# Will this change to a Trainium2 kernel pass its check?

The kernel runs 3 model parts in a row (f5, fnetb, gmlpl) on the 8 cores of one Trainium2 chip. It is written with Tile and Bass and kept as a source tree under src/, which a build step joins into one file. The check builds it, runs it in the instruction-level simulator with the race detector on, and compares the outputs with a reference. The source before the change passes.

## The change

~~~diff
--- a/src/f5/attention.py
+++ b/src/f5/attention.py
@@ -67,25 +67,28 @@
             last = nc.tensor.transpose(out[:, i * 128 : (i + 1) * 128], b.mix[:, 3 * half + i, :], self.consts.eye)
         s.wait(nc.vector, s.up("pe", last))
         self.line = s.up("dve", nc.vector.tensor_copy(b.mixT[:, half * HALF : (half + 1) * HALF], out))
-def attend(nc, arena, b, consts, s):
+def attend(nc, arena, b, consts, s, late):
     at = Attention(nc, arena, b, consts, s)
     ahead = iter([(n, i) for n in range(UNITS) for i in range(3)] + [None] * AHEAD)
     for _ in range(AHEAD):
         at.maximum(*next(ahead))
+    q, v = late(nc, arena, s, b)
     for n in range(UNITS):
         at.row(n)
         for i in range(3):
             at.weight(n, 2 * i)
             at.weight(n, 2 * i + 1)
             if n:
+                s.wait(nc.tensor, *((v,) if n == 1 and i == 0 else ()))
                 at.mix(n - 1, i)
             maximum = next(ahead)
             if maximum:
+                s.wait(nc.tensor, *(q if maximum == (2, 0) else ()))
                 at.maximum(*maximum)
     at.turn(0)
     for i in range(3):
         at.mix(UNITS - 1, i)
     at.turn(1)
     s.keep(b.q0[:, :], b.q1[:, :], b.k0[:, :], b.k1[:, :], b.v[:, :, :, :], b.pT[:, :, :, :], b.mix[:, :, :], b.mixT[:, :], b.negmax16[:, :], b.rsum[:, :, :],
-           consts.all[:, :], *arena.banks(*range(8)), by="pe act dve")
+           consts.all[:, :], *arena.banks(*range(8)), by="pe act dve pool")
 
--- a/src/f5/project.py
+++ b/src/f5/project.py
@@ -39,39 +39,33 @@
         for k in range(KD):
             last = nc.tensor.matmul(out[:, i * 128 : (i + 1) * 128], b.hT[:, k, a * 128 : (a + 1) * 128], b.wv[:, k, :], start=k == 0, stop=k == KD - 1)
     return s.up("pe", last)
-def keep_values(nc, arena, s, b, marks):
-    for g in range(2):
-        dst = b.v[:, 3 * g : 3 * g + 3, :, 0:E]
-        src = arena.bank(6 + g, 384).rearrange("p (i h e) -> p i h e", i=3, h=2)
-        bv = b.bv[:, :].rearrange("p (h e) -> p h e", h=2).unsqueeze(1).broadcast_to([128, 3, 2, E])
-        s.wait(nc.vector, marks[g])
-        last = s.up("dve", nc.vector.tensor_tensor(dst, src, bv, ALU.add))
-    return last
-def raw(nc, arena, s, b, cols, done):
-    return [s.up("act", activate(nc, arena, s, b, cols, part, h, done)) for part in range(2) for h in range(2)]
-def activate(nc, arena, s, b, cols, part, h, done):
+def keep_values(nc, arena, s, b, g, mark=None):
+    dst = b.v[:, 3 * g : 3 * g + 3, :, 0:E]
+    src = arena.bank(6 + g, 384).rearrange("p (i h e) -> p i h e", i=3, h=2)
+    bv = b.bv[:, :].rearrange("p (h e) -> p h e", h=2).unsqueeze(1).broadcast_to([128, 3, 2, E])
+    s.wait(nc.vector, mark)
+    return s.up("dve", nc.vector.tensor_tensor(dst, src, bv, ALU.add))
+def raw(nc, arena, s, b, cols, part, h, done):
     dst, bias = ((b.qraw, "b_q"), (b.kraw, "b_k"))[part]
     s.wait(nc.scalar, done[2 * part + h])
-    return nc.scalar.activation(dst[:, h * HALF : (h + 1) * HALF], arena.bank(2 * part + h, HALF), ACTF.Identity, bias=cols.col(bias), scale=1.0)
-def swap(nc, arena, s, b, consts, made, part, free):
-    src, done = (b.qraw, b.kraw)[part], []
-    for h in range(2):
-        s.wait(nc.tensor, made[2 * part + h], free[h])
-        out = arena.bank((4, 0)[part] + h, HALF)
-        done.append(s.up("pe", nc.tensor.matmul(out, consts.swap, src[:, h * HALF : (h + 1) * HALF], start=True, stop=True)))
-    return done
-def rotate(nc, arena, s, b, swapped, part):
+    ins = nc.scalar.activation(dst[:, h * HALF : (h + 1) * HALF], arena.bank(2 * part + h, HALF), ACTF.Identity, bias=cols.col(bias), scale=1.0)
+    return s.up("act", ins)
+def swap(nc, arena, s, b, consts, part, h, made, free=None):
+    src = (b.qraw, b.kraw)[part]
+    s.wait(nc.tensor, made, free)
+    return s.up("pe", nc.tensor.matmul(arena.bank((4, 2)[part] + h, HALF), consts.swap, src[:, h * HALF : (h + 1) * HALF], start=True, stop=True))
+def sine(nc, arena, s, b, part, h, mark):
+    tmp, at = (b.rot, b.rot2)[part], slice(h * HALF, (h + 1) * HALF)
+    s.wait(nc.vector, mark)
+    return s.up("dve", nc.vector.tensor_tensor(tmp[:, at], arena.bank((4, 2)[part] + h, HALF), b.sinT[:, at], ALU.mult))
+def rotated(nc, s, b, part, at, mark):
     src, tmp = ((b.qraw, b.rot), (b.kraw, b.rot2))[part]
-    for h in range(2):
-        at = slice(h * HALF, (h + 1) * HALF)
-        s.wait(nc.vector, swapped[h])
-        sine = s.up("dve", nc.vector.tensor_tensor(tmp[:, at], arena.bank((4, 0)[part] + h, HALF), b.sinT[:, at], ALU.mult))
-    turned = s.up("dve", nc.vector.tensor_tensor(src[:, :], src[:, :], b.cosT[:, :], ALU.mult))
+    turned = s.up("dve", nc.vector.tensor_tensor(src[:, at], src[:, at], b.cosT[:, at], ALU.mult))
     dsts = ((b.q0, b.q1), (b.k0, b.k1))[part]
     for engine in (nc.vector, nc.gpsimd):
-        s.wait(engine, sine, turned)
-    s.up("dve", nc.vector.tensor_tensor(dsts[0][0:E, :], tmp[0:E, :], src[0:E, :], ALU.add))
-    s.up("pool", nc.gpsimd.tensor_tensor(dsts[1][E:, :], tmp[E:, :], src[E:, :], ALU.add))
+        s.wait(engine, mark, turned)
+    second = s.up("pool", nc.gpsimd.tensor_tensor(dsts[1][E:, at], tmp[E:, at], src[E:, at], ALU.add))
+    return s.up("dve", nc.vector.tensor_tensor(dsts[0][0:E, at], tmp[0:E, at], src[0:E, at], ALU.add)), second
 def prepare(nc, s, b):
     fills = ((b.v[:, :, :, E : E + 1], 1.0), (b.q0[E:, :], 0.0), (b.k0[E:, :], 0.0), (b.k0[E : E + 1, :], 1.0),
              (b.q1[0:E, :], 0.0), (b.k1[0:E, :], 0.0), (b.k1[0:1, :], 1.0))
@@ -81,18 +75,25 @@
     prepare(nc, s, b)
     marks = hidden(nc, arena, s, b, stream)
     done = queries_and_keys(nc, arena, s, b, marks)
-    made = raw(nc, arena, s, b, cols, done)
-    first = values(nc, arena, s, b, marks, 0)
-    q = swap(nc, arena, s, b, consts, made, 0, marks[4:6])
-    second = values(nc, arena, s, b, marks, 1)
-    k = swap(nc, arena, s, b, consts, made, 1, made[0:2])
-    s.wait(nc.tensor, made[3])
-    s.up("pe", warm(nc, arena, consts, 2, WARM_ROPE))
-    rotate(nc, arena, s, b, q, 0)
-    rotate(nc, arena, s, b, k, 1)
-    s.wait(nc.tensor, keep_values(nc, arena, s, b, (first, second)))
-    modulate.turn_gates(nc, s, b, consts, arena.bank(6, 128, rows=48))
-    s.keep(b.hT[:, :, :], b.wq[:, :, :], b.wk[:, :, :], b.wv[:, :, :], b.qraw[:, :], b.kraw[:, :], b.rot[:, :], b.rot2[:, :], b.q0[:, :], b.q1[:, :], b.k0[:, :], b.k1[:, :],
-           b.v[:, :, :, :], by="pe act dve pool")
+    k_raw = [raw(nc, arena, s, b, cols, 1, h, done) for h in range(2)]
+    q_raw = [raw(nc, arena, s, b, cols, 0, h, done) for h in range(2)]
+    gates = modulate.turn_gates(nc, s, b, consts, arena.bank(5, 128, rows=48))
+    values(nc, arena, s, b, marks, 0)
+    k = [swap(nc, arena, s, b, consts, 1, h, k_raw[h]) for h in range(2)]
+    q = [swap(nc, arena, s, b, consts, 0, h, q_raw[h], (None, gates)[h]) for h in range(2)]
+    v = values(nc, arena, s, b, marks, 1)
+    warm(nc, arena, consts, 0, WARM_ROPE)
+    sine(nc, arena, s, b, 1, 0, k[0])
+    rotated(nc, s, b, 1, slice(0, T), sine(nc, arena, s, b, 1, 1, k[1]))
+    rotated(nc, s, b, 0, slice(0, HALF), sine(nc, arena, s, b, 0, 0, q[0]))
+    sine(nc, arena, s, b, 0, 1, q[1])
+    keep_values(nc, arena, s, b, 1, v)
+    s.keep(b.hT[:, :, :], b.wq[:, :, :], b.wk[:, :, :], b.wv[:, :, :], b.qraw[:, :], b.kraw[:, :], b.rot[:, :], b.rot2[:, :], b.q0[:, :], b.q1[:, :],
+           b.k0[:, :], b.k1[:, :], b.v[:, :, :, :], by="pe act dve pool")
     s.keep(b.mod[:, :, :], b.cosT[:, :], b.sinT[:, :], b.bv[:, :], cols.cols[:, :], consts.all[:, :], consts.raw[:, :], *arena.banks(*range(8)), by="pe act dve")
+def late(nc, arena, s, b):
+    q = rotated(nc, s, b, 0, slice(HALF, T), None)
+    v = keep_values(nc, arena, s, b, 0)
+    s.keep(b.qraw[:, :], b.rot[:, :], b.cosT[:, :], b.bv[:, :], by="dve pool")
+    return q, v
 
--- a/src/schedule.py
+++ b/src/schedule.py
@@ -35,9 +35,8 @@
     stream.load([w_mod[0], x[2], w_mod[1]])
     stream.load([(dst[:, :, :], chunks(ins["f5_w_" + n])) for n, dst in (("q", b.wq), ("k", b.wk), ("v", b.wv))])
     stream.load([(b.bv[:, :], ins["f5_b_v"].partition_broadcast(128)), *consts.late(nc)])
-def own_loads(stream, b, f, ins, me):
-    stream.together([(b.x_own[BLOCK * i : BLOCK * (i + 1), :], ins["f5_x"][bass.ds(me * BLOCK + 256 * (2 - i), BLOCK), :]) for i in range(3)])
-    stream.together(loads.token_tables(f, ins, me, 2 * (me // 2) + (me + 1) % 2))
+def own_rows(b, ins, me):
+    return [(b.x_own[BLOCK * i : BLOCK * (i + 1), :], ins["f5_x"][bass.ds(me * BLOCK + 256 * (2 - i), BLOCK), :]) for i in range(3)]
 def blocks_of(out, rows, n):
     return [(out[256 * (n - 1 - k) : 256 * (n - k), :].rearrange("(c i) d -> c i d", i=BLOCK), rows[:, BLOCK * k : BLOCK * (k + 1), :]) for k in range(n)]
 def gmlp_loads(stream, g, own, ins, me):
@@ -88,11 +87,12 @@
             stream.together([(b.rows[0:1, n * D : (n + 1) * D], ins[w].unsqueeze(0)) for n, w in enumerate(("f5_b_o", "f5_b_down"))])
             modulate.gates(nc, b, scratch)
             me = nc.sync.partition_id()
-            own_loads(stream, b, f, ins, me)
+            stream.together(own_rows(b, ins, me))
+            with sections.open("attention", "pe act dve pool") as s:
+                attention.attend(nc, arena, b, consts, s, project.late)
+            stream.together(loads.token_tables(f, ins, me, 2 * (me // 2) + (me + 1) % 2))
             stream.hold()
             stream.load(b.w_down.loads(ins["f5_w_down"]) + weights[0][0:1])
-            with sections.open("attention", "pe act dve") as s:
-                attention.attend(nc, arena, b, consts, s)
             with sections.open("tables", "pe act pool") as s:
                 tables.turn(nc, arena, s, f, consts, 6)
             keep_warm(nc, arena, sections, consts, 4, WARM_MIX)
~~~

## Review

The diff moves the last steps of the second query half and of one value group out of run in project.py into a function late in the same file, which attention.py calls. From the diff's hunk in src/f5/project.py: which banks, tiles and marks do hidden, queries_and_keys, values and prepare use before the changed part?

~~~text
$ cat -n src/f5/project.py | sed -n '1,80p'
1	from concourse import mybir
2	from src.f5 import modulate
3	from src.common.warm import warm
4	from src.f5.config import E, KD, KT, T, WARM_ROPE
5	from src.f5.rope import by_position, by_row
6	ALU, ACTF = mybir.AluOpType, mybir.ActivationFunctionType
7	HALF = T // 2
8	BY_ACT = (1, 4, 6)
9	def hidden(nc, arena, s, b, stream):
10	    ready = modulate.one_plus(nc, s, b)
11	    s.wait(nc.vector, ready)
12	    stream.step(nc.vector)
13	    s.wait(nc.scalar, ready)
14	    mod, marks = modulate.flat(b), []
15	    for k in range(KD):
16	        dst, src = by_position(b.hT[:, k, :]), by_row(arena.bank16(k, T))
17	        shift, scale = mod[:, k : k + 1], mod[:, 8 + k : 9 + k]
18	        if k in BY_ACT:
19	            marks.append(s.up("act", nc.scalar.activation(dst, src, ACTF.Identity, bias=shift, scale=scale)))
20	        else:
21	            marks.append(s.up("dve", nc.vector.tensor_scalar(dst, src, scale, shift, ALU.mult, ALU.add)))
22	    return marks
23	def queries_and_keys(nc, arena, s, b, marks):
24	    s.wait(nc.tensor, *marks[0:4])
25	    done = []
26	    for k in range(KD):
27	        s.wait(nc.tensor, marks[k])
28	        for part in range(2):
29	            for h in range(2):
30	                ins = nc.tensor.matmul(arena.bank(2 * part + h, HALF), (b.wq, b.wk)[part][:, k, :], b.hT[:, k, h * HALF : (h + 1) * HALF], start=k == 0, stop=k == KD - 1)
31	                if k == KD - 1:
32	                    done.append(s.up("pe", ins))
33	    return done
34	def values(nc, arena, s, b, marks, g):
35	    out = arena.bank(6 + g, 384)
36	    s.wait(nc.tensor, marks[6 + g])
37	    for i in range(3):
38	        a = 3 * g + i
39	        for k in range(KD):
40	            last = nc.tensor.matmul(out[:, i * 128 : (i + 1) * 128], b.hT[:, k, a * 128 : (a + 1) * 128], b.wv[:, k, :], start=k == 0, stop=k == KD - 1)
41	    return s.up("pe", last)
42	def keep_values(nc, arena, s, b, marks):
43	    for g in range(2):
44	        dst = b.v[:, 3 * g : 3 * g + 3, :, 0:E]
45	        src = arena.bank(6 + g, 384).rearrange("p (i h e) -> p i h e", i=3, h=2)
46	        bv = b.bv[:, :].rearrange("p (h e) -> p h e", h=2).unsqueeze(1).broadcast_to([128, 3, 2, E])
47	        s.wait(nc.vector, marks[g])
48	        last = s.up("dve", nc.vector.tensor_tensor(dst, src, bv, ALU.add))
49	    return last
50	def raw(nc, arena, s, b, cols, done):
51	    return [s.up("act", activate(nc, arena, s, b, cols, part, h, done)) for part in range(2) for h in range(2)]
52	def activate(nc, arena, s, b, cols, part, h, done):
53	    dst, bias = ((b.qraw, "b_q"), (b.kraw, "b_k"))[part]
54	    s.wait(nc.scalar, done[2 * part + h])
55	    return nc.scalar.activation(dst[:, h * HALF : (h + 1) * HALF], arena.bank(2 * part + h, HALF), ACTF.Identity, bias=cols.col(bias), scale=1.0)
56	def swap(nc, arena, s, b, consts, made, part, free):
57	    src, done = (b.qraw, b.kraw)[part], []
58	    for h in range(2):
59	        s.wait(nc.tensor, made[2 * part + h], free[h])
60	        out = arena.bank((4, 0)[part] + h, HALF)
61	        done.append(s.up("pe", nc.tensor.matmul(out, consts.swap, src[:, h * HALF : (h + 1) * HALF], start=True, stop=True)))
62	    return done
63	def rotate(nc, arena, s, b, swapped, part):
64	    src, tmp = ((b.qraw, b.rot), (b.kraw, b.rot2))[part]
65	    for h in range(2):
66	        at = slice(h * HALF, (h + 1) * HALF)
67	        s.wait(nc.vector, swapped[h])
68	        sine = s.up("dve", nc.vector.tensor_tensor(tmp[:, at], arena.bank((4, 0)[part] + h, HALF), b.sinT[:, at], ALU.mult))
69	    turned = s.up("dve", nc.vector.tensor_tensor(src[:, :], src[:, :], b.cosT[:, :], ALU.mult))
70	    dsts = ((b.q0, b.q1), (b.k0, b.k1))[part]
71	    for engine in (nc.vector, nc.gpsimd):
72	        s.wait(engine, sine, turned)
73	    s.up("dve", nc.vector.tensor_tensor(dsts[0][0:E, :], tmp[0:E, :], src[0:E, :], ALU.add))
74	    s.up("pool", nc.gpsimd.tensor_tensor(dsts[1][E:, :], tmp[E:, :], src[E:, :], ALU.add))
75	def prepare(nc, s, b):
76	    fills = ((b.v[:, :, :, E : E + 1], 1.0), (b.q0[E:, :], 0.0), (b.k0[E:, :], 0.0), (b.k0[E : E + 1, :], 1.0),
77	             (b.q1[0:E, :], 0.0), (b.k1[0:E, :], 0.0), (b.k1[0:1, :], 1.0))
78	    for dst, value in fills:
79	        s.wait(nc.gpsimd, s.up("pool", nc.gpsimd.memset(dst, value)))
80	def run(nc, arena, s, b, cols, consts, stream):
~~~

The lines show raw in banks 0 to 3, values in banks 6 and 7, and PE waiting on every entry of marks in queries_and_keys; prepare fills q, k and v constants on gpsimd. From the diff's attend in src/f5/attention.py: which banks do maximum, weight, mix and row use while late still reads bank 6, and which q columns does maximum read?

~~~text
$ cat -n src/f5/attention.py | sed -n '1,80p'
1	from concourse import mybir
2	from src.f5.config import E, KT, SCALE, T
3	ALU, ACTF, AX = mybir.AluOpType, mybir.ActivationFunctionType, mybir.AxisListType
4	HALF = T // 2
5	UNITS = 4
6	AHEAD = 4
7	class Attention:
8	    def __init__(self, nc, arena, b, consts, s):
9	        self.nc, self.arena, self.b, self.consts, self.s = nc, arena, b, consts, s
10	        self.top, self.spent, self.made, self.eaten = [], [], [], []
11	        self.line = self.mixed = None
12	    def operands(self, n):
13	        b, h = self.b, n % 2
14	        return ((b.q0, b.k0), (b.q1, b.k1))[h] + ((E, 0)[h],)
15	    def maximum(self, n, i):
16	        nc, s, b, (q, k, _) = self.nc, self.s, self.b, self.operands(n)
17	        m, a = len(self.top), 3 * (n // 2) + i
18	        out = self.arena.bank(2 * (m % 2), T)
19	        if m >= 2:
20	            s.wait(nc.tensor, self.top[m - 2])
21	        for at, size in ((0, 512), (512, 256)):
22	            last = nc.tensor.matmul(out[:, at : at + size], q[:, a * 128 : (a + 1) * 128], k[:, at : at + size], start=True, stop=True)
23	        s.wait(nc.vector, s.up("pe", last))
24	        self.top.append(s.up("dve", nc.vector.tensor_reduce(b.negmax16[:, m : m + 1], out, AX.X, ALU.max, negate=True)))
25	    def row(self, n):
26	        nc, s, b, (q, _, row) = self.nc, self.s, self.b, self.operands(n)
27	        line = self.arena.bank(7, HALF)[row : row + 1, :]
28	        s.wait(nc.tensor, self.line)
29	        s.wait(nc.tensor, self.top[3 * n + 2])
30	        for i in range(3):
31	            last = nc.tensor.matmul(line[:, i * 128 : (i + 1) * 128], b.negmax16[:, 3 * n + i : 3 * n + i + 1], self.consts.eye, start=True, stop=True)
32	        s.wait(nc.scalar, s.up("pe", last))
33	        half = n // 2
34	        self.line = s.up("act", nc.scalar.copy(q[row : row + 1, half * HALF : (half + 1) * HALF], line))
35	    def weight(self, n, a):
36	        nc, s, b, (q, k, _) = self.nc, self.s, self.b, self.operands(n)
37	        w, half = len(self.spent), n // 2
38	        out = self.arena.bank(4 + w % 2, HALF)
39	        if a == 0:
40	            s.wait(nc.tensor, self.line)
41	        if w >= 2:
42	            s.wait(nc.tensor, self.spent[w - 2])
43	        s.wait(nc.scalar, s.up("pe", nc.tensor.matmul(out, k[:, a * 128 : (a + 1) * 128], q[:, half * HALF : (half + 1) * HALF], start=True, stop=True)))
44	        if a == 0 and n >= 2:
45	            s.wait(nc.scalar, self.eaten[n - 2])
46	        self.spent.append(s.up("act", nc.scalar.activation(b.pT[:, n % 2, a, :], out, ACTF.Exp, scale=SCALE)))
47	    def mix(self, n, i):
48	        nc, s, b, h, half = self.nc, self.s, self.b, n % 2, n // 2
49	        out = self.arena.bank(6, 3 * (E + 1))
50	        if i == 0:
51	            s.wait(nc.tensor, self.spent[6 * n + 5], self.mixed)
52	        for a in range(KT):
53	            last = nc.tensor.matmul(out[:, i * (E + 1) : (i + 1) * (E + 1)], b.pT[:, n % 2, a, i * 128 : (i + 1) * 128], b.v[:, a, h, :], start=a == 0, stop=a == KT - 1)
54	        if i < 2:
55	            return
56	        self.eaten.append(s.up("pe", last))
57	        o = out.rearrange("p (i e) -> p i e", i=3)
58	        s.wait(nc.vector, self.eaten[n])
59	        s.wait(nc.vector, s.up("dve", nc.vector.reciprocal(b.rsum[:, :, :], o[:, :, E : E + 1])))
60	        dst = b.mix[:, 3 * half : 3 * half + 3, h * E : (h + 1) * E]
61	        self.mixed = s.up("dve", nc.vector.tensor_tensor(dst, o[:, :, 0:E], b.rsum[:, :, :].broadcast_to([128, 3, E]), ALU.mult))
62	    def turn(self, half):
63	        nc, s, b = self.nc, self.s, self.b
64	        out = self.arena.bank16(7, HALF)
65	        s.wait(nc.tensor, self.mixed, self.line)
66	        for i in range(3):
67	            last = nc.tensor.transpose(out[:, i * 128 : (i + 1) * 128], b.mix[:, 3 * half + i, :], self.consts.eye)
68	        s.wait(nc.vector, s.up("pe", last))
69	        self.line = s.up("dve", nc.vector.tensor_copy(b.mixT[:, half * HALF : (half + 1) * HALF], out))
70	def attend(nc, arena, b, consts, s):
71	    at = Attention(nc, arena, b, consts, s)
72	    ahead = iter([(n, i) for n in range(UNITS) for i in range(3)] + [None] * AHEAD)
73	    for _ in range(AHEAD):
74	        at.maximum(*next(ahead))
75	    for n in range(UNITS):
76	        at.row(n)
77	        for i in range(3):
78	            at.weight(n, 2 * i)
79	            at.weight(n, 2 * i + 1)
80	            if n:
~~~

The lines show maximum in banks 0 to 3, weight in 4 and 5, mix in 6, row and turn in 7, with q columns from 384 first read at unit 2. Hazards: section counts and a None wait, keep called twice, bank 6 and 7 reuse, attention reads of qraw after reuse, stream order. From the diff's sections.open: where are the section, its wait, up and keep defined?

~~~text
$ grep -rnE 'def (open|wait|up|keep|step|together|load|hold|turn_gates|one_plus|gates|token_tables|warm|own_rows|banks|bank|bank16)\b|^class |keep_warm\(|own_loads|sections\.open' src
src/gmlpl/norm.py:4:def own_rows(nc, s, g, consts, ready):
src/gmlpl/plan.py:3:class Buffers:
src/schedule.py:38:def own_loads(stream, b, f, ins, me):
src/schedule.py:78:            with sections.open("front", "pe act dve pool") as s:
src/schedule.py:81:            keep_warm(nc, arena, sections, consts, 7, WARM_MOD, cols=128, at=384)
src/schedule.py:85:            with sections.open("project", "pe act dve pool") as s:
src/schedule.py:91:            own_loads(stream, b, f, ins, me)
src/schedule.py:94:            with sections.open("attention", "pe act dve") as s:
src/schedule.py:96:            with sections.open("tables", "pe act pool") as s:
src/schedule.py:98:            keep_warm(nc, arena, sections, consts, 4, WARM_MIX)
src/schedule.py:101:            with sections.open("tail", "pe act dve pool") as s:
src/schedule.py:104:            with sections.open("vectors0", "pe act") as s:
src/schedule.py:106:            keep_warm(nc, arena, sections, consts, 4, WARM_END)
src/schedule.py:119:                with sections.open(f"fnet{i}", "pe act dve pool") as s:
src/schedule.py:121:                keep_warm(nc, arena, sections, consts, 2, FN_WARM_END[i])
src/schedule.py:126:                    with sections.open("between", "dve pool") as s:
src/schedule.py:129:                with sections.open("residual", "pool") as s:
src/schedule.py:131:                with sections.open("vectors1", "pe act") as s:
src/schedule.py:138:            with sections.open("own", "dve pool") as s:
src/schedule.py:142:        with sections.open("wpos", "pe dve pool") as s:
src/schedule.py:145:            with sections.open("project", "pe act dve") as s:
src/schedule.py:149:            with sections.open("gate", "pe act dve pool") as s:
src/schedule.py:151:            keep_warm(nc, arena, sections, consts, 0, WARM_PARTS)
src/schedule.py:155:            with sections.open("total", "pe act dve") as s:
src/common/norm.py:3:class Norm:
src/common/warm.py:1:def warm(nc, arena, consts, bank, n, cols=400, at=0):
src/common/warm.py:6:def keep_warm(nc, arena, sections, consts, bank, n, **where):
src/common/warm.py:9:    with sections.open("warm", "pe") as s:
src/common/section.py:3:class Section:
src/common/section.py:6:    def up(self, line, ins, *final):
src/common/section.py:14:    def wait(self, engine, *marks):
src/common/section.py:18:    def keep(self, *tensors, by):
src/common/section.py:27:class Sections:
src/common/section.py:32:    def open(self, name, lines):
src/common/arena.py:9:class Region:
src/common/arena.py:17:class Arena:
src/common/arena.py:26:    def bank(self, b, cols=BANK, rows=128, at=0):
src/common/arena.py:29:    def bank16(self, b, cols=2 * BANK, rows=128, at=0):
src/common/arena.py:32:    def banks(self, *numbers):
src/common/stream.py:2:class Stream:
(62 lines in all)
~~~

The grep places Section at src/common/section.py line 3, up at 6, wait at 14, keep at 18, open at 32, and Stream at src/common/stream.py line 2. From those hits: does wait accept None or a wait with no mark, and does keep called twice in one section hold both lists?

~~~text
$ cat -n src/common/section.py | sed -n '1,60p'
1	from contextlib import contextmanager
2	LINES = ("pe", "act", "dve", "pool", "dma")
3	class Section:
4	    def __init__(self, sems):
5	        self.sems, self.count, self.done, self.kept = sems, dict.fromkeys(sems, 0), {}, []
6	    def up(self, line, ins, *final):
7	        step = 16 if line == "dma" else 1
8	        self.count[line] += step
9	        ins.then_inc(self.sems[line], step)
10	        mark = (self.sems[line], self.count[line])
11	        if final:
12	            self.done.setdefault(mark, []).extend(final)
13	        return mark
14	    def wait(self, engine, *marks):
15	        for mark in marks:
16	            if mark is not None:
17	                engine.wait_ge(*mark)
18	    def keep(self, *tensors, by):
19	        self.kept.append((tensors, by))
20	    def close(self):
21	        for line, n in self.count.items():
22	            if n:
23	                self.done.setdefault((self.sems[line], n), [])
24	        for tensors, by in self.kept:
25	            for line in by.split():
26	                self.done[(self.sems[line], self.count[line])].extend(tensors)
27	class Sections:
28	    def __init__(self, tc):
29	        self.tc, self.turn = tc, dict.fromkeys(LINES, 0)
30	        self.sems = {line: [tc.alloc_semaphore(f"{line}_{i}") for i in range(2)] for line in LINES}
31	    @contextmanager
32	    def open(self, name, lines):
33	        sems = {}
34	        for line in lines.split():
35	            sems[line] = self.sems[line][self.turn[line] % 2]
36	            self.turn[line] += 1
37	        s = Section(sems)
38	        with self.tc.tile_critical(name=name, done=s.done):
39	            yield s
40	            s.close()
~~~

The diff changes own_loads to stream.together(own_rows) and moves token_tables past attention, and the grep placed Stream at src/common/stream.py line 2: which queue and which waits do together, load, hold and step carry?

~~~text
$ cat -n src/common/stream.py | sed -n '1,70p'
1	RING = 8
2	class Stream:
3	    def __init__(self, tc):
4	        self.tc, self.n = tc, 0
5	        self.ring = [tc.alloc_semaphore(f"load_{i}") for i in range(RING)]
6	        self.pace, self.steps = tc.alloc_semaphore("pace"), 0
7	    def load(self, loads, queue=None):
8	        queue = queue or self.tc.nc.sync
9	        for dst, src in loads:
10	            sem = self.ring[self.n % RING]
11	            with self.tc.tile_critical(name=f"load_{self.n}", done={(sem, 16): [dst.tensor.ap()]}):
12	                queue.dma_start(out=dst, in_=src).then_inc(sem, 16)
13	            self.n += 1
14	    def together(self, loads, queue=None):
15	        sem = self.ring[self.n % RING]
16	        whole = {dst.tensor.name: dst.tensor.ap() for dst, _ in loads}
17	        with self.tc.tile_critical(name=f"load_{self.n}", done={(sem, 16 * len(loads)): list(whole.values())}):
18	            for dst, src in loads:
19	                (queue or self.tc.nc.sync).dma_start(out=dst, in_=src).then_inc(sem, 16)
20	        self.n += 1
21	    def step(self, engine):
22	        engine.nop().then_inc(self.pace, 1)
23	        self.steps += 1
24	    def hold(self, ahead=1):
25	        with self.tc.tile_critical(name=f"hold_{self.steps + ahead}", done={}):
26	            self.tc.nc.sync.wait_ge(self.pace, self.steps + ahead)
27	def chunks(w):
28	    return w.rearrange("(k p) n -> p k n", p=128)
~~~

Section.wait skips None, keep appends so both lists hold, and close attaches kept tensors to each line's last count. Stream puts loads on sync unless a queue is passed, with one ring semaphore for each load and one for a whole together group, and hold waits on sync for steps plus one by default. From the diff's hunks in src/schedule.py: what runs around attention, which pool holds b and f, and when are they opened and released?

~~~text
$ cat -n src/schedule.py | sed -n '26,105p'
26	    x = [(dst, chunks(ins["f5_x"][256 * (2 - i) : 256 * (3 - i), :])) for i, dst in enumerate(b.x.all())]
27	    cs = [(b.cs[:, i, 2 * a : 2 * a + 2, :], chunks(ins["f5_" + n][256 * (2 - a) : 256 * (3 - a), :])) for i, n in enumerate(("cos", "sin")) for a in range(3)]
28	    names = [("b_q", "f5_b_q"), ("b_k", "f5_b_k")] + [(f"{v}_a{i}", f"fnetb_{v}_a{i}") for i in (0, 1) for v in "gb"] + [("g_g", "gmlpl_g_a0"), ("g_b", "gmlpl_b_a0")]
29	    names += [("b_up", "f5_b_up"), ("b_up0", "fnetb_b_m0up"), ("b_up1", "fnetb_b_m1up")]
30	    stream.load([*consts.early(nc), x[0], x[1]])
31	    stream.together([early.load("cond", ins["f5_cond"][0, :]), early.load("b_mod", ins["f5_b_mod"])], nc.scalar)
32	    stream.together(cs)
33	    stream.together([cols.load(name, ins[src]) for name, src in names], nc.scalar)
34	    w_mod = b.w_mod.loads(ins["f5_w_mod"])
35	    stream.load([w_mod[0], x[2], w_mod[1]])
36	    stream.load([(dst[:, :, :], chunks(ins["f5_w_" + n])) for n, dst in (("q", b.wq), ("k", b.wk), ("v", b.wv))])
37	    stream.load([(b.bv[:, :], ins["f5_b_v"].partition_broadcast(128)), *consts.late(nc)])
38	def own_loads(stream, b, f, ins, me):
39	    stream.together([(b.x_own[BLOCK * i : BLOCK * (i + 1), :], ins["f5_x"][bass.ds(me * BLOCK + 256 * (2 - i), BLOCK), :]) for i in range(3)])
40	    stream.together(loads.token_tables(f, ins, me, 2 * (me // 2) + (me + 1) % 2))
41	def blocks_of(out, rows, n):
42	    return [(out[256 * (n - 1 - k) : 256 * (n - k), :].rearrange("(c i) d -> c i d", i=BLOCK), rows[:, BLOCK * k : BLOCK * (k + 1), :]) for k in range(n)]
43	def gmlp_loads(stream, g, own, ins, me):
44	    w = ins["gmlpl_w_in0"]
45	    for row in (g.bv, g.bpos, g.bout):
46	        stream.tc.nc.gpsimd.memset(row[:, :], 0.0)
47	    wp = ins["gmlpl_w_pos0"].rearrange("(c u q) t -> u c q t", c=8, u=2)
48	    bp = ins["gmlpl_b_pos0"].rearrange("(c u q) o -> o u c q", c=8, u=2)
49	    stream.together([(g.wp_rows[:, u, :], wp[u]) for u in range(2)])
50	    stream.load([(g.w_v[:, :, :], chunks(w[:, bass.ds(me * MINE + 3072, MINE)])), (g.w_u[:, :, :], chunks(w[:, bass.ds(me * MINE, MINE)]))])
51	    stream.load([(g.bv[0:1, :], ins["gmlpl_b_in0"][bass.ds(me * MINE + 3072, MINE)].unsqueeze(0))])
52	    stream.load([own.load("b_u", ins["gmlpl_b_in0"][bass.ds(me * MINE, MINE)])])
53	    stream.load([(dst[:, :], ins["gmlpl_" + n].partition_broadcast(128)) for n, dst in (("g_s0", g.gs), ("b_s0", g.bs))])
54	    stream.together([(g.bpos[0:1, u * 128 : (u + 1) * 128], bp[:, u]) for u in range(2)])
55	    stream.load([(g.w_out[:, :, :], chunks(ins["gmlpl_w_out0"])), (g.bout[0:1, :], ins["gmlpl_b_out0"].unsqueeze(0))])
56	def run(tc, ins, outs):
57	    nc = tc.nc
58	    ins = {k: v[(slice(None),) * len(v.shape)] for k, v in ins.items()}
59	    outs = [v[:, :] for v in outs]
60	    arena = Arena(nc, 206 * K)
61	    const = Region(*ZONES["const"])
62	    consts = Consts(arena, const)
63	    early = Columns(arena, const, "early", [("cond", 8), ("b_mod", 6)])
64	    parts = [("b_q", 1), ("b_k", 1)] + [(f"{v}_a{i}", 6) for i in (0, 1) for v in "gb"]
65	    cols = Columns(arena, const, "vectors", parts + [("g_g", 8), ("g_b", 8), ("b_up", 16), ("b_up0", 12), ("b_up1", 12)])
66	    own = Columns(arena, const, "own", [("b_u", 3)])
67	    b = Buffers(arena, ZONES)
68	    f = FnetBuffers(arena, ZONES)
69	    g = GmlpBuffers(arena, ZONES, 36 * K)
70	    sections, stream = Sections(tc), Stream(tc)
71	    scratch = nc.dram_tensor("gate_rows", [48, 128], F32)
72	    y0 = nc.dram_tensor("y0_rows", [CORES, OWN, D], BF16)
73	    y1 = nc.dram_tensor("y1_rows", [CORES, 64, 768], BF16)
74	    weights = [loads.weights(f, ins, i) for i in range(2)]
75	    with tc.manual_schedule(engines=set(ORDERED)):
76	        first_loads(nc, stream, b, early, cols, consts, ins)
77	        with open_to(tc, b.mod[:, :, :]) as cc:
78	            with sections.open("front", "pe act dve pool") as s:
79	                front.run(nc, arena, s, b, consts, early, cols)
80	            gather_columns(cc, b.mod, b.mod_own)
81	            keep_warm(nc, arena, sections, consts, 7, WARM_MOD, cols=128, at=384)
82	        with open_to(tc, b.mixR[:, :, :]) as cc:
83	            stream.hold()
84	            stream.load(b.w_o.loads(ins["f5_w_o"]) + b.w_up.loads(ins["f5_w_up"]))
85	            with sections.open("project", "pe act dve pool") as s:
86	                project.run(nc, arena, s, b, cols, consts, stream)
87	            nc.gpsimd.memset(b.rows[:, :], 0.0)
88	            stream.together([(b.rows[0:1, n * D : (n + 1) * D], ins[w].unsqueeze(0)) for n, w in enumerate(("f5_b_o", "f5_b_down"))])
89	            modulate.gates(nc, b, scratch)
90	            me = nc.sync.partition_id()
91	            own_loads(stream, b, f, ins, me)
92	            stream.hold()
93	            stream.load(b.w_down.loads(ins["f5_w_down"]) + weights[0][0:1])
94	            with sections.open("attention", "pe act dve") as s:
95	                attention.attend(nc, arena, b, consts, s)
96	            with sections.open("tables", "pe act pool") as s:
97	                tables.turn(nc, arena, s, f, consts, 6)
98	            keep_warm(nc, arena, sections, consts, 4, WARM_MIX)
99	            scatter_columns(cc, b.mixR, b.mixT)
100	        with open_to(tc, f.x0[:, :, :], f.xp[64:, :], y0[:, :, :], sems=4) as cc:
101	            with sections.open("tail", "pe act dve pool") as s:
102	                tail.run(nc, arena, s, b, consts, cols, stream)
103	            stream.together(vectors.load(f, ins, 0))
104	            with sections.open("vectors0", "pe act") as s:
105	                vectors.spread(nc, arena, s, f, consts)
~~~

The schedule shows token_tables before and w_down after hold, with tables after attention; b and f are Buffers and FnetBuffers placed through ZONES, and nothing releases them in these lines. The diff's tiles qraw, rot, cosT, bv and x_own come from there: at which zones and offsets are they, the f tables and w_down placed?

~~~text
$ grep -rnE 'ZONES|Region\(|\.take\(|\.at\(|skip|self\.(qraw|kraw|rot|rot2|cosT|sinT|bv|x_own|w_down|rows|gate|gates|cs|x|xT|cosR|tok)\b.*=' src
src/gmlpl/plan.py:7:                setattr(self, name, arena.place("gm_" + name, region.take(shape, dtype), shape, dtype))
src/gmlpl/plan.py:8:        lay(Region(behind, zones["ffn"][0] + zones["ffn"][1] - behind), w_v=([128, KD, MINE], BF16), w_u=([128, KD, MINE], BF16), w_out=([128, KF, D], BF16),
src/gmlpl/plan.py:11:        lay(Region(*zones["act"]), hT=([128, KD, T], BF16), v=([128, KT, MINE], BF16), vn=([128, KT, MINE], BF16), uT=([128, KF, T], BF16),
src/gmlpl/plan.py:13:        lay(Region(*zones["fnet"]), xcat=([128, D], BF16), xn=([ROWS, D], BF16), xall=([128, KT, D], BF16), recv0=([128, D], BF16), recv1=([128, D], BF16),
src/schedule.py:24:ZONES = dict(ffn=(0, 64 * K), fnet=(64 * K, 54 * K), proj=(118 * K, 16 * K), front=(134 * K, 49 * K), f5=(183 * K, 15 * K + 512), small=(198 * K + 512, 512), const=(199 * K, 5 * K), ct=(204 * K, 2 * K), act=(158 * K, 25 * K))
src/schedule.py:61:    const = Region(*ZONES["const"])
src/schedule.py:67:    b = Buffers(arena, ZONES)
src/schedule.py:68:    f = FnetBuffers(arena, ZONES)
src/schedule.py:69:    g = GmlpBuffers(arena, ZONES, 36 * K)
src/common/columns.py:8:        self.rows = arena.place(name + "_rows", region.take([128, 128], BF16), [n, 128], BF16)
src/common/columns.py:9:        self.cols = arena.place(name + "_cols", region.take([128, n], F32), [128, n], F32)
src/common/columns.py:12:        return (self.rows[first : first + n, :], vector.rearrange("(k p) -> k p", p=128))
src/common/columns.py:17:        s.keep(self.rows[:, :], self.cols[:, :], by=" ".join(line for line in s.sems if line in ("pe", "dve", "act")))
src/common/pieces.py:7:        self.parts = [arena.place(f"{name}_{i}", region.take(shape, dtype), shape, dtype) for i in range(n)]
src/common/pieces.py:19:        self.parts = [arena.place(f"{name}_{i}", region.take(shape, dtype), shape, dtype) for i in range(n)]
src/fnetb/plan.py:8:                setattr(self, name, arena.place("fn_" + name, region.take(shape, dtype), shape, dtype))
src/fnetb/plan.py:9:        first, second = Region(*zones["fnet"]), Region(*zones["ffn"])
src/fnetb/plan.py:13:        lay(Region(zones["f5"][0], 4096), ct_rows=([128, 2, SLOTS * 128], BF16), ct_turn=([128, 2, SLOTS, 128], BF16))
src/fnetb/plan.py:14:        lay(Region(*zones["proj"]), rows=([1, 5 * D], BF16), ga=([128, D], BF16), gb=([128, D], BF16), bb=([128, D], BF16))
src/fnetb/plan.py:15:        lay(Region(*zones["act"]), x0=([128, SLOTS, D], BF16), uT=([128, KD, 2 * MINE], BF16), z=([128, D], F32), zn=([128, D], BF16),
src/fnetb/plan.py:18:        lay(Region(*zones["front"]), spare=([128, 2 * HALF_FF], BF16), x2=([128, D], F32), bab=([128, D], F32), spare2=([128, D], F32),
src/fnetb/plan.py:20:        lay(Region(*zones["small"]), stats=([128, 2, 6], F32), mv=([128, 2], F32), rstd=([128, 1], F32), nbias=([128, 1], F32),
src/fnetb/plan.py:23:        self.x = (self.x0, self.x1)
src/fnetb/ffn.py:13:                last = nc.tensor.matmul(dst, f.up[i].at(k, j * 128, (j + 1) * 128), f.xT[:, k, :], start=k == 0, stop=k == KD - 1)
src/f5/plan.py:8:                setattr(self, name, arena.place("f5_" + name, region.take(shape, dtype), shape, dtype))
src/f5/plan.py:10:            return Region(region.next, region.end - region.next)
src/f5/plan.py:11:        region = Region(*zones["ffn"])
src/f5/plan.py:13:        self.w_down = Rows(arena, region, "f5_w_down", [128, KF, D], 4)
src/f5/plan.py:14:        self.w_o = Rows(arena, Region(*zones["proj"]), "f5_w_o", [128, KD, D], 2)
src/f5/plan.py:15:        front = Region(*zones["front"])
src/f5/plan.py:18:        self.x = Rows(arena, region, "f5_x", [128, KT, D], 3)
src/f5/plan.py:25:        lay(Region(*zones["front"]), rows=([128, 2 * D], BF16), x1=([OWN, D], F32), xn1=([OWN, D], BF16), h2T=([128, KD, OWN], BF16))
src/f5/plan.py:26:        lay(Region(zones["fnet"][0] + 4096, 3072), cos2=([128, KT, 128], BF16), sin2=([128, KT, 128], BF16))
src/f5/plan.py:27:        lay(Region(*zones["f5"]), cs=([128, 2, KT, 32], BF16), cosT=([128, T], BF16), sinT=([128, T], BF16), bv=([128, 128], BF16),
src/f5/ffn.py:15:                last = nc.tensor.matmul(dst, b.w_up.at(k, f * 128, (f + 1) * 128), b.h2T[:, k, :], start=k == 0, stop=k == KD - 1)
~~~

The grep puts ct_rows and ct_turn of fnetb at the base of zone f5, where src/f5/plan.py line 27 also puts cs, cosT, sinT and bv, and b.rows at the base of front; other bytes are not shown. From those hits: where do qraw, rot, v, pT, x_own and w_down lie, and do loads ahead of attention overlap what late reads?

~~~text
$ cat -n src/f5/plan.py | sed -n '1,40p'
1	from src.common.arena import BF16, F32, Region
2	from src.common.pieces import Cols, Rows
3	from src.f5.config import D, E, FF, KD, KF, KT, OWN, T
4	class Buffers:
5	    def __init__(self, arena, zones):
6	        def lay(region, **tensors):
7	            for name, (shape, dtype) in tensors.items():
8	                setattr(self, name, arena.place("f5_" + name, region.take(shape, dtype), shape, dtype))
9	        def rest(region):
10	            return Region(region.next, region.end - region.next)
11	        region = Region(*zones["ffn"])
12	        self.w_up = Cols(arena, region, "f5_w_up", [128, KD, FF], 4)
13	        self.w_down = Rows(arena, region, "f5_w_down", [128, KF, D], 4)
14	        self.w_o = Rows(arena, Region(*zones["proj"]), "f5_w_o", [128, KD, D], 2)
15	        front = Region(*zones["front"])
16	        lay(front, wq=([128, KD, 128], BF16), wk=([128, KD, 128], BF16), wv=([128, KD, 128], BF16), hT=([128, KD, T], BF16))
17	        region = rest(front)
18	        self.x = Rows(arena, region, "f5_x", [128, KT, D], 3)
19	        self.w_mod = Rows(arena, region, "f5_w_mod", [128, KD, 768], 2)
20	        lay(rest(front), qraw=([128, T], BF16), kraw=([128, T], BF16), rot=([128, T], BF16), rot2=([128, T], BF16),
21	            q0=([128, T], BF16), q1=([128, T], BF16), k0=([128, T], BF16), k1=([128, T], BF16),
22	            v=([128, KT, 2, E + 1], BF16), pT=([128, 2, KT, T // 2], BF16),
23	            mix=([128, KT, 128], BF16), mixT=([128, T], BF16), mixR=([128, KD, OWN], BF16))
24	        lay(rest(front), hidT=([128, KF, OWN], BF16), y=([OWN, 768], BF16), y_rest=([OWN, 256], BF16))
25	        lay(Region(*zones["front"]), rows=([128, 2 * D], BF16), x1=([OWN, D], F32), xn1=([OWN, D], BF16), h2T=([128, KD, OWN], BF16))
26	        lay(Region(zones["fnet"][0] + 4096, 3072), cos2=([128, KT, 128], BF16), sin2=([128, KT, 128], BF16))
27	        lay(Region(*zones["f5"]), cs=([128, 2, KT, 32], BF16), cosT=([128, T], BF16), sinT=([128, T], BF16), bv=([128, 128], BF16),
28	            x_own=([OWN, D], BF16), gates=([OWN, 2, D], F32),
29	            nbias=([128, KT, 1], F32), mod_own=([128, 6], F32), mod=([128, 8, 6], F32), modT=([48, 128], F32),
30	            silu=([128, 8], F32), silu16=([128, 8], BF16), stats=([128, KT, 2, 6], F32), mv=([128, KT, 2], F32),
31	            rstd=([128, KT, 1], F32), negmax16=([128, 2 * KT], BF16), rsum=([128, 3, 1], F32))
~~~

Tile qraw starts after hT, while rows at the base of front covers wq and wk; cosT, sinT and bv fill bytes 768 to 4096 of zone f5, x_own follows. Open: token_tables' tiles, and whether turn_gates returns a mark for the bank 5 read. From the diff's names turn_gates and token_tables: what does turn_gates return, and which tile does token_tables write?

~~~text
$ grep -rnE 'turn_gates|modT|def gates|gate_rows|scratch|def one_plus|ct_rows|ct_turn|token_tables|return s\.up|SLOTS =|stream\.step|WARM_ROPE =|return ready' src
src/schedule.py:40:    stream.together(loads.token_tables(f, ins, me, 2 * (me // 2) + (me + 1) % 2))
src/schedule.py:71:    scratch = nc.dram_tensor("gate_rows", [48, 128], F32)
src/schedule.py:89:            modulate.gates(nc, b, scratch)
src/fnetb/mix.py:12:            stream.step(nc.tensor)
src/fnetb/config.py:3:KD, KF, SLOTS = D // 128, HALF_FF // 128, T // MINE
src/fnetb/norm2.py:12:            stream.step(nc.vector)
src/fnetb/tables.py:2:    rows = f.ct_rows[:, :, :].rearrange("t w (a c u p) -> t w a u c p", a=2, c=8, u=2)
src/fnetb/tables.py:4:        dst = f.ct_turn[:, :, j, :].rearrange("t w (c p) -> t w c p", c=8)
src/fnetb/tables.py:10:            ins = nc.tensor.transpose(out[:, j * 128 : (j + 1) * 128], f.ct_turn[:, part, j, :], consts.eye)
src/fnetb/tables.py:13:    s.keep(f.ct_rows[:, :, :], f.ct_turn[:, :, :, :], f.ct[:, :, :, :], consts.all[:, :], *arena.banks(bank, bank + 1), by="pe act pool")
src/fnetb/plan.py:13:        lay(Region(zones["f5"][0], 4096), ct_rows=([128, 2, SLOTS * 128], BF16), ct_turn=([128, 2, SLOTS, 128], BF16))
src/fnetb/loads.py:3:def token_tables(f, ins, pid, sibling):
src/fnetb/loads.py:7:            out.append((f.ct_rows[32 * r : 32 * r + 32, part, :], ins["fnetb_" + name][bass.ds(core * 32 + 256 * block, 32), :]))
src/f5/project.py:12:    stream.step(nc.vector)
src/f5/project.py:41:    return s.up("pe", last)
src/f5/project.py:94:    modulate.turn_gates(nc, s, b, consts, arena.bank(6, 128, rows=48))
src/f5/modulate.py:9:    return s.up("dve", nc.vector.tensor_tensor(b.silu16[:, :], b.silu[:, :], cond, ALU.mult))
src/f5/modulate.py:15:    return s.up("pe", last)
src/f5/modulate.py:20:    return s.up("dve", nc.vector.tensor_tensor(b.mod_own[:, :], outs[1], b.mod_own[:, :], ALU.add), b.mod_own[:, :])
src/f5/modulate.py:23:def one_plus(nc, s, b):
src/f5/modulate.py:28:def turn_gates(nc, s, b, consts, out):
src/f5/modulate.py:30:    return s.up("dve", nc.vector.tensor_copy(b.modT[:, :], out), b.modT[:, :])
src/f5/modulate.py:31:def gates(nc, b, scratch):
src/f5/modulate.py:32:    nc.sync.dma_start(out=scratch[:, :], in_=b.modT[:, :])
src/f5/modulate.py:34:        row = scratch[8 * m : 8 * m + 8, :].rearrange("k p -> (k p)")
src/f5/plan.py:29:            nbias=([128, KT, 1], F32), mod_own=([128, 6], F32), mod=([128, 8, 6], F32), modT=([48, 128], F32),
src/f5/ln1.py:29:        return s.up("pe", last)
src/f5/oproj.py:13:    return s.up("dve", nc.vector.tensor_tensor(out, gate, add, ALU.add), *final)
src/f5/oproj.py:21:            stream.step(nc.tensor)
~~~

turn_gates line 30 returns a dve mark with modT as a final tensor; token_tables writes ct_rows, which shares with ct_turn a 4096-byte region at the base of zone f5, where cosT and bv lie too. Open: whether a critical section waits on every engine for kept tensors, whether aliased addresses order the load, and when pool semaphores clear. From sections.open's tc.tile_critical: where does the library define it?

~~~text
$ grep -rnE 'def (tile_critical|manual_schedule|alloc_semaphore|_critical\w*)|done=|sem_clear|clear_sem|critical.*(wait|clear|semaphore|overlap)|overlap.*(wait|critical|bytes)' lib/concourse
(library or docs, not printed)
~~~

The grep points to tile_critical in lib/concourse/tile_rust.pyi at line 849, and alloc_semaphore at 734. From the section's tc.tile_critical: which engines wait at entry, and how are semaphores cleared before another section reuses them?

~~~text
$ cat -n lib/concourse/tile_rust.pyi | sed -n '846,922p'
(library or docs, not printed)
~~~

The stub at 849 gives tile_critical's signature alone, so these lines did not show its entry waits or semaphore clearing. The grep of src closes token_tables' target as ct_rows; the pool parity shift and aliased ct_rows over cosT still rest on the contract of done. From the parameter done: do the docs say how marks work?

~~~text
$ grep -rnE 'tile_critical|done=|manual_schedule|reuse.*semaphore|semaphore.*(reset|clear|zero)|overlapping (bytes|addresses|memory)|same (bytes|address)' docs
(library or docs, not printed)
~~~

The docs grep pointed to docs/trainium-docs/programming-models/02-tile.md lines 118 to 184: the values listed in done count from the section's entry. Semaphore reuse is thereby likely sound; ORDERED's engines were not shown. The question for the check: does the delayed ct_rows load over cosT, with late inside attention, pass?

## Verdict

1. The change runs k first, swaps k into banks 2 and 3, turns gates in bank 5, and puts the second q half and value group 0 into attention.
2. Banks before: PE waited for keep_values. Now k swap waits k_raw on the same bank, q swap half 1 waits turn_gates' dve mark (modulate.py 30), and hidden's reads were awaited at project.py 27. Bank 6: mix waits v. Bank 7: keep_values(1) precedes the reductions that row awaits (attention.py 29). The bank reuse is closed.
3. Late q: maximum (2,0) waits both q marks, before row(2), weight(2) and unit 3. Earlier units read columns below 384. The row copies touch other partitions than the late adds. DVE reaches late after four reductions that do not need it, so no cycle shows.
4. None marks are skipped (section.py 16). DVE already waited q[1] and v; Pool waits turned. Both keep lists are appended, and pool has a count.
5. Heaviest risk: ct_rows lies at the base of f5 (fnetb/plan.py 13), over cosT (f5/plan.py 27), which late reads. The old load preceded attention. It now follows, and late keeps cosT and bv by dve and pool. x_own lies behind bv. Closed, given that Tile orders placed aliases, likely from 02-tile.md.
6. Sync: ct_rows still precedes hold, and tables follows. ORDERED was not read, so this stays open, with a hang unlikely. Pool's semaphore parity shifts; done counts from entry, likely safe.

Forecast: passes.

## The check

~~~text
tile_stack_f5_fnetb_gmlpl.py: 40 modules, 1335 lines
Relative error of output 0 in the simulator: 2.444e-03
Relative error of output 1 in the simulator: 4.543e-03
Relative error of output 2 in the simulator: 6.082e-03
1 passed
~~~

## What the pass rests on

The place of the token_tables load behind attention in src/schedule.py remains the order chosen, because ct_rows shares bytes with cosT, which late reads inside attention. No output of the kernel without that order has been printed yet. What does the check report when the load stands directly behind own_rows, ahead of attention?

The ct_rows region starts at the base of zone f5 (src/fnetb/plan.py line 13) and cosT lies 768 bytes into that zone, behind cs (src/f5/plan.py line 27). With the load ahead of attention, Tile likely orders it between project and attention without a race, so the bytes of cosT belong to ct_rows when rotated multiplies the second half of qraw by cosT.

~~~diff
--- a/src/schedule.py
+++ b/src/schedule.py
@@ -88,9 +88,9 @@
             modulate.gates(nc, b, scratch)
             me = nc.sync.partition_id()
             stream.together(own_rows(b, ins, me))
+            stream.together(loads.token_tables(f, ins, me, 2 * (me // 2) + (me + 1) % 2))
             with sections.open("attention", "pe act dve pool") as s:
                 attention.attend(nc, arena, b, consts, s, project.late)
-            stream.together(loads.token_tables(f, ins, me, 2 * (me // 2) + (me + 1) % 2))
             stream.hold()
             stream.load(b.w_down.loads(ins["f5_w_down"]) + weights[0][0:1])
             with sections.open("tables", "pe act pool") as s:
~~~

The build likely succeeds, and the simulator likely stops with a bad read: late's multiplication by f5_cosT, "potentially conflicting with" a write through fn_ct_rows. No race and no deadlock is expected.

~~~text
tile_stack_f5_fnetb_gmlpl.py: 40 modules, 1335 lines
E   concourse.bass_interp.WorkerFailure: Worker process crashed during simulation: 1 (exit code 1), 2 (exit code 1), 3 (exit code 1), 4 (exit code 1), 5 (exit code 1), 6 (exit code 1), 7 (exit code 1), 8 (exit code 1)
E   Worker 1 raised RuntimeError: Attempt to read data for sbuf tensor timed_kernel/f5_cosT_149 (id: 62) accessed memory that's potentially conflicting with
E     - timed_kernel/fn_ct_rows_175 (debug: Some(OpDebugInfo(OpDebugInfoData { op_name: None, tensorizer_id: None, filename: Some("tile_stack_f5_fnetb_gmlpl.py"), lineno: Some(28), bass_funcname: Some("common_arena__Arena.place"), kernel_name: Some("test_tile_stack_f5_fnetb_gmlpl:timed_kernel"), 
E    [len(self.mem_ids) = 152]
E   caused by RuntimeError: in instruction I-881: OpDebugInfo(OpDebugInfoData { op_name: None, tensorizer_id: None, filename: Some("tile_stack_f5_fnetb_gmlpl.py"), lineno: Some(667), bass_funcname: Some("f5_project__rotated"), kernel_name: Some("test_tile_stack_f5_fnetb_gmlpl:timed_kernel"), 
E   (The other workers' errors are in this exception's `raised`, and on stderr.)
1 failed
~~~

## Why

In the change, late multiplies the second half of qraw by cosT inside the attention section, where rotate did so in project before. In src/schedule.py the token_tables load of ct_rows moves behind that section. Both tiles lie in zone f5: ct_rows at its base (src/fnetb/plan.py line 13), cosT behind cs (src/f5/plan.py line 27). With just that load put back ahead of attention, the run stopped in rotated, on a read of f5_cosT potentially conflicting with fn_ct_rows; with it behind attention, the check passed. The runs do not isolate the q and v waits in attend, the bank 5 mark of turn_gates, or late's keep.

In these versions, the kernel held where the ct_rows load stood after the last read of cosT, and failed where it stood before one.

Read before the verdict: src/f5/project.py:1-80, src/f5/attention.py:1-80, src/common/section.py:1-60, src/common/stream.py:1-70, src/schedule.py:26-105, src/f5/plan.py:1-40, lib/concourse/tile_rust.pyi:846-922.
